# Will this change to a Trainium2 kernel pass its check?

The kernel runs 3 model parts in a row (unet, mamba780, pythia1b) on the 8 cores of one Trainium2 chip. It is written with Tile and Bass and kept as a source tree under src/, which a build step joins into one file. The check builds it, runs it in the instruction-level simulator with the race detector on, and compares the outputs with a reference. The source before the change passes.

## The change

~~~diff
--- a/src/common/project.py
+++ b/src/common/project.py
@@ -1,6 +1,6 @@
 from src.common.exchange import arrival
 ALL = range(10)
-def pieces(k, n, value, cut, width, products):
+def pieces(k, n, value, cut, width, products, aside=None):
     def part(product, chunks, a, b, first, last):
         bank, lhs, rhs, done = product
         for ch in chunks:
@@ -8,7 +8,9 @@
         if last and done is not None:
             mm.then_inc(done, 1)
     k.pe.wait_ge(arrival(k, n, "A"), value)
-    for p in products:
+    for i, p in enumerate(products):
+        if aside and aside[0] == i:
+            aside[1](k)
         part(p, range(8), 0, cut, True, False)
     k.pe.wait_ge(arrival(k, n, "F"), 2 * value)
     for p in products:
--- a/src/mamba/conv.py
+++ b/src/mamba/conv.py
@@ -1,8 +1,7 @@
 from src.common.kernel import ACT, ALU
 TAPS = (3, 4, 0, 1, 2)
 LEFT = 8
-PLACE = (1, 2, 0, 3, 4)
-READY = (2, 3, 1, 7, 8)
+READY = (5, 6, 4, 7, 8)
 def pad(k):
     k.dve.memset(k.sb["gT24"][:], 0.0)
     k.dve.memset(k.sb["uS"][:, :, 0:LEFT], 0.0).then_inc(k.sem("mc.dv"), 1)
@@ -13,7 +12,7 @@
     v.tensor_tensor(k.sb["uS"][:, x, LEFT : LEFT + 384], k.ps[1 + x][:, 0:384], k.sb["Rb"][:], ALU.mult).then_inc(k.sem("mc.dv"), 1)
 def taps(k, x):
     pe, s = k.pe, k.sb
-    pe.wait_ge(k.sem("mc.dv"), 2 + PLACE[x])
+    pe.wait_ge(k.sem("mc.dv"), 2 + x)
     for j in range(4):
         at = LEFT - 3 + j
         mm = pe.matmul(k.ps[1 + x][:, 0:384], s["dg"][:, 4 * TAPS[x] + j], s["uS"][:, x, at : at + 384], start=(j == 0), stop=(j == 3))
--- a/src/mamba/decay.py
+++ b/src/mamba/decay.py
@@ -5,8 +5,8 @@
     s, v, a, dv, ac = k.sb, k.dve, k.act, k.sem("md.dv"), k.sem("md.ac")
     a.wait_ge(k.sem("mp.dv"), 5)
     a.activation(s["na"][:], s["b18"][:, 6:12], ACT.Exp).then_inc(ac, 1)
-    v.wait_ge(k.sem("mj.pe"), 6)
-    v.wait_ge(k.sem("mn.pool"), 1)
+    v.wait_ge(k.sem("mj.pe"), 3)
+    v.wait_ge(k.sem("mn.ac"), 2)
     v.tensor_tensor(blocks(s["dx"][:]), blocks(bank[:, 0:18]), s["rst"][:].unsqueeze(2).to_broadcast([128, 3, 6]), ALU.mult).then_inc(dv, 1)
     v.wait_ge(dv, 1)
     v.tensor_tensor(blocks(s["dx"][:]), blocks(s["dx"][:]), s["b18"][:, 0:6].unsqueeze(1).to_broadcast([128, 3, 6]), ALU.add).then_inc(dv, 1)
@@ -39,13 +39,18 @@
     a.activation(s["er"][:], s["nrl"][:], ACT.Exp, scale=-1.0).then_inc(ac, 1)
     a.activation(s["de"][:], s["de"][:], ACT.Exp).then_inc(ac, 1)
     a.activation(s["et"][:], s["tot"][:], ACT.Exp).then_inc(ac, 1)
-def fades(k, g, bank):
+def factors(k):
+    s, v, dv = k.sb, k.dve, k.sem("md.dv")
+    v.wait_ge(k.sem("md.ac"), 7)
+    v.tensor_tensor(s["f2"][:], s["dt"][:, 0:12], s["de"][:, 0:12], ALU.mult).then_inc(dv, 1)
+    v.wait_ge(dv, 10)
+    v.tensor_tensor(s["f3"][:], s["f2"][:, 0:6], s["et"][:, 6:12], ALU.mult).then_inc(dv, 1)
+def fades(k, g, bank, sem, value):
     s, pe, a, fp, fa = k.sb, k.pe, k.act, k.sem("mf.pe"), k.sem("mf.ac")
     n = 4 if g < 4 else 2
     if g == 0:
-        pe.wait_ge(k.sem("md.dv"), 9)
-    elif g >= 2:
-        pe.wait_ge(fa, 4 * (g - 1))
+        pe.wait_ge(k.sem("md.dv"), 6)
+    pe.wait_ge(k.sem(sem), value)
     pe.matmul(bank[:, 0 : 128 * n], s["eye_bf"][:], s["mask4"][:, 0 : 128 * n], start=True, stop=False)
     for i in range(n):
         q = 4 * g + i
--- a/src/mamba/gate.py
+++ b/src/mamba/gate.py
@@ -1,20 +1,17 @@
 from src.common.kernel import ACT, ALU, BF
 from src.common.turn import columns, turn as turn_blocks
 from src.mamba.config import MINE
-def copy_z(k, c, bank):
+from src.mamba.ssd import CARRIED_DV, INSIDE
+def silu(k, c, bank):
     k.act.wait_ge(k.sem("mj.pe"), 11 - c)
-    k.act.wait_ge(k.sem("mn.pool"), 1)
-    k.act.activation(k.sb["sz"][:, c], bank[:, 0:MINE], ACT.Identity, scale=k.sb["rst"][:, c : c + 1]).then_inc(k.sem("mg.z"), 1)
-def silu(k, c):
-    k.act.wait_ge(k.sem("mg.z"), 3 - c)
-    k.act.activation(k.sb["sz"][:, c], k.sb["sz"][:, c], ACT.Silu).then_inc(k.sem("mg.ac"), 1)
+    k.act.activation(k.sb["sz"][:, c], bank[:, 0:MINE], ACT.Silu, scale=k.sb["rst"][:, c : c + 1]).then_inc(k.sem("mg.ac"), 1)
 def gate(k, c, bank):
     s, v, a = k.sb, k.dve, k.act
-    v.wait_ge(k.sem("ms.pe"), 10 - 2 * c)
+    v.wait_ge(k.sem("ms.pe"), INSIDE[c])
     v.wait_ge(k.sem("mg.ac"), 3 - c)
     y = bank[:, 0:MINE]
     if c:
-        v.wait_ge(k.sem("ms.dv"), 14 - c)
+        v.wait_ge(k.sem("ms.dv"), CARRIED_DV[c])
         v.tensor_tensor(s["ysum"][:, c - 1], y, s["ysum"][:, c - 1], ALU.add).then_inc(k.sem("mg.dv"), 1)
         v.wait_ge(k.sem("mg.dv"), 3 - c)
         y = s["ysum"][:, c - 1]
--- a/src/mamba/norm.py
+++ b/src/mamba/norm.py
@@ -1,9 +1,8 @@
 from src.common.exchange import arrival
 from src.common.kernel import ACT, ALU
-from src.common.roots import by_pool
 from src.mamba.config import CH, CHUNKS, EPS
 GATHER = 4
-SPLIT = (("mn.sqd", range(0, 6)), ("mn.sqa", range(6, 10)))
+SPLIT = (("mn.sqd", range(0, 7)), ("mn.sqa", range(7, 10)))
 def squares(k):
     y, sq = k.sb["yT"], k.sb["sq"]
     for eng in (k.dve, k.act):
@@ -23,11 +22,14 @@
     mm.then_inc(tp, 1)
     v.wait_ge(tp, 1)
     v.tensor_scalar(s["rst"][:], bank[:, 0:3], 1.0 / CH, EPS, ALU.mult, ALU.add).then_inc(dv, 1)
-    k.pool.wait_ge(dv, 1)
-    by_pool(k, s["rst"][:]).then_inc(k.sem("mn.pool"), 1)
+    a, ac, rst = k.act, k.sem("mn.ac"), s["rst"][:]
+    a.wait_ge(dv, 1)
+    a.activation(rst, rst, ACT.Ln).then_inc(ac, 1)
+    a.wait_ge(ac, 1)
+    a.activation(rst, rst, ACT.Exp, scale=-0.5).then_inc(ac, 1)
 def spread(k, bank):
     s, pe, tp = k.sb, k.pe, k.sem("mn.pe")
-    pe.wait_ge(k.sem("mn.pool"), 1)
+    pe.wait_ge(k.sem("mn.ac"), 2)
     for i in range(3):
         mm = pe.matmul(bank[:, 128 * i : 128 * i + 128], s["rst"][:, i : i + 1].to_broadcast([128, 128]), s["eye"][:])
     mm.then_inc(tp, 1)
--- a/src/mamba/plan.py
+++ b/src/mamba/plan.py
@@ -26,9 +26,10 @@
     ("gcol", (P, 17), F32), ("tapc", (P, 20), F32), ("b18", (P, 18), F32), ("skc", (P, 3), F32), ("rst", (P, 3), F32),
     ("dx", (P, 18), F32), ("dl", (P, 18), F32), ("dt", (P, 18), F32), ("da", (P, 18), F32), ("na", (P, 6), F32), ("nrl", (P, 18), F32),
     ("tot", (P, 18), F32), ("er", (P, 18), F32), ("de", (P, 18), F32), ("et", (P, 18), F32), ("ssq", (P, 3), F32),
-    ("rs", (96, 3), F32), ("rs24", (24, 1), F32), ("pickx", (P, 80), F32)])
+    ("rs", (96, 3), F32), ("rs24", (24, 1), F32), ("pickx", (P, 80), F32),
+    ("f2", (P, 12), F32), ("f3", (P, 6), F32)])
 PLAN += pack("UG", 12288, [("pb2", (P, CH), BF)])
-PLAN += pack("MA", 16992, [("rxs", (96, 3, 512), BF)])
+PLAN += pack("MA", 16992, [("rxs", (96, 3, 512), BF), ("vald3", (P, MINE), BF)])
 FIRST = UNET_LOADS
 L_U, L_UX, L_BC, L_BCX, L_Z, L_ZX, L_KP = range(FIRST, FIRST + 7)
 LOADS = FIRST + 7
--- a/src/mamba/proj.py
+++ b/src/mamba/proj.py
@@ -1,14 +1,16 @@
+from src.common.exchange import arrival
 from src.common.project import pieces, whole
 from src.mamba.config import BC, MINE, U
 from src.mamba.norm import GATHER
-def first(k, banks):
+def first(k, banks, aside):
     y, w = k.sb["yT"], k.sb["wub"]
     k.pe.wait_ge(k.sem("mp.w"), 14)
     pieces(k, GATHER, 48, 256, 384, [
-        (bank, lambda ch, at=at: w[:, ch, at : at + 128], lambda ch, a, b: y[:, ch, a:b], k.sem("mj.pe")) for bank, at in zip(banks, (U, BC, BC + 128))])
+        (bank, lambda ch, at=at: w[:, ch, at : at + 128], lambda ch, a, b: y[:, ch, a:b], k.sem("mj.pe")) for bank, at in zip(banks, (U, BC, BC + 128))], (2, aside))
 def dt(k, bank):
     y, w = k.sb["yT"], k.sb["wdt"]
-    k.pe.wait_ge(k.sem("un.y"), 4)
+    for piece, value in (("F", 96), ("B", 48)):
+        k.pe.wait_ge(arrival(k, GATHER, piece), value)
     k.pe.wait_ge(k.sem("mp.w"), 23)
     for i in range(3):
         whole(k, bank[:, 6 * i : 6 * i + 6], lambda ch: y[:, ch, 128 * i : 128 * i + 128], lambda ch: w[:, ch], k.sem("mj.pe"))
--- a/src/mamba/rows.py
+++ b/src/mamba/rows.py
@@ -3,7 +3,7 @@
 from src.common.roots import by_pool
 from src.mamba.config import CH, EPS, INNER, ROWS
 BLOCKS = (2, 1, 0)
-WHO = "ddadaaaaa"
+WHO = "ddaaaaaaa"
 def residual(k):
     s, p = k.sb, k.pool
     p.wait_ge(k.sem("un.y"), 4)
@@ -50,7 +50,7 @@
     eng.wait_ge(k.sem("mr.pe"), x + 1)
     (eng.copy if WHO[x] == "a" else eng.tensor_copy)(dst, bank[:]).then_inc(copied(k, x)[0], 1)
 def partial_send(k, j):
-    k.pool.wait_ge(k.sem("mg.r24"), 64)
+    k.pool.wait_ge(k.sem("mr.s"), 48)
     for x in range(3 * j, 3 * j + 3):
         k.pool.wait_ge(*copied(k, x))
     src = k.sb["pb"][:, j] if j < 2 else k.sb["pb2"][:]
--- a/src/mamba/ssd.py
+++ b/src/mamba/ssd.py
@@ -1,5 +1,8 @@
 from src.common.kernel import ALU, BF
 from src.mamba.config import HEAD, HEADS, MINE
+INSIDE, CARRIED_PE, CARRIED_DV = {2: 5, 1: 8, 0: 9}, {2: 6, 1: 10}, {2: 11, 1: 13}
+FIRST_DV = {2: 6, 1: 8, 0: 10}
+STATE_DV, STATE_PE, COPIED_DV = {2: 5, 1: 7}, {2: 4, 1: 7}, {2: 9, 1: 12}
 def heads(ap):
     return ap.rearrange("p (h e) -> p h e", h=HEADS)
 def over(col, c, n):
@@ -14,8 +17,8 @@
     a.wait_ge(k.sem("ms.pe"), 1)
     a.copy(s["link"][:], bank[:, 0:384]).then_inc(k.sem("ms.ac"), 1)
     v.wait_ge(k.sem("ms.ac"), 1)
-    for c in range(3):
-        v.wait_ge(k.sem("mf.ac"), 6 * c + 6)
+    v.wait_ge(k.sem("mf.ac"), 18)
+    for c in (2, 1, 0):
         e = s["E"][:, 6 * c : 6 * c + 6]
         v.tensor_tensor(e, e, s["link"][:, 128 * c : 128 * c + 128].unsqueeze(1).to_broadcast([128, HEADS, 128]), ALU.mult).then_inc(k.sem("ms.dv"), 1)
 def turn(k):
@@ -31,35 +34,37 @@
     for c in range(2):
         mm = pe.transpose(b5[:, 512 + 128 * c : 640 + 128 * c], s["putT"][:, 128 * c : 128 * c + 128], eye[:])
     mm.then_inc(sp, 1)
+def turned(k, c):
+    b4, b5 = k.ps[4][:].bitcast(BF), k.ps[5][:].bitcast(BF)
+    return heads(b4[:, 512 * c : 512 * c + 384] if c < 2 else b5[:, 0:384])
 def values(k):
     s, v, a, sp, dv = k.sb, k.dve, k.act, k.sem("ms.pe"), k.sem("ms.dv")
-    b4, b5 = k.ps[4][:].bitcast(BF), k.ps[5][:].bitcast(BF)
     a.wait_ge(sp, 3)
-    a.copy(s["put2"][:].rearrange("p c n -> p (c n)"), b5[:, 512:768]).then_inc(k.sem("ms.ac"), 1)
+    a.copy(s["put2"][:].rearrange("p c n -> p (c n)"), k.ps[5][:].bitcast(BF)[:, 512:768]).then_inc(k.sem("ms.ac"), 1)
     v.wait_ge(sp, 2)
-    for c in range(2):
-        v.tensor_tensor(heads(s["vald"][:, c]), heads(b4[:, 512 * c : 512 * c + 384]), over(s["dt"], c, HEAD), ALU.mult).then_inc(dv, 1)
-    v.wait_ge(k.sem("md.ac"), 7)
-    for c in range(2):
-        v.wait_ge(dv, 4 + c)
-        v.tensor_tensor(heads(s["vald2"][:, c]), heads(s["vald"][:, c]), over(s["de"], c, HEAD), ALU.mult).then_inc(dv, 1)
+    v.tensor_tensor(heads(s["vald3"][:]), turned(k, 0), over(s["f3"], 0, HEAD), ALU.mult).then_inc(dv, 1)
+    v.tensor_tensor(heads(s["vald2"][:, 1]), turned(k, 1), over(s["f2"], 1, HEAD), ALU.mult).then_inc(dv, 1)
     v.wait_ge(k.sem("ms.ac"), 2)
-    v.tensor_tensor(heads(s["vald"][:, 2]), heads(b5[:, 0:384]), over(s["dt"], 2, HEAD), ALU.mult).then_inc(dv, 1)
-def states(k, bank1, bank2):
-    s, pe, v, sp, dv = k.sb, k.pe, k.dve, k.sem("ms.pe"), k.sem("ms.dv")
-    pe.wait_ge(dv, 7)
+    v.tensor_tensor(heads(s["vald"][:, 2]), turned(k, 2), over(s["dt"], 2, HEAD), ALU.mult).then_inc(dv, 1)
+def late_values(k, c):
+    s, v, dv = k.sb, k.dve, k.sem("ms.dv")
+    if c == 1:
+        v.tensor_tensor(heads(s["vald2"][:, 0]), turned(k, 0), over(s["f2"], 0, HEAD), ALU.mult).then_inc(dv, 1)
+    v.tensor_tensor(heads(s["vald"][:, c]), turned(k, c), over(s["dt"], c, HEAD), ALU.mult).then_inc(dv, 1)
+def state(k, n, bank):
+    s, pe = k.sb, k.pe
+    pe.wait_ge(k.sem("ms.dv"), STATE_DV[n])
     pe.wait_ge(k.sem("ms.ac"), 2)
-    for c, bank in enumerate((bank1, bank2)):
-        pe.matmul(bank[:, 0:MINE], s["put2"][:, c], s["vald2"][:, c]).then_inc(sp, 1)
-    v.wait_ge(sp, 4)
-    v.tensor_copy(s["S1"][:], bank1[:, 0:MINE]).then_inc(dv, 1)
-    v.tensor_tensor(heads(s["Rb"][:]), heads(bank1[:, 0:MINE]), over(s["et"], 1, HEAD), ALU.mult).then_inc(dv, 1)
-    v.wait_ge(sp, 5)
-    v.wait_ge(dv, 10)
-    v.tensor_tensor(s["S2"][:], s["Rb"][:], bank2[:, 0:MINE], ALU.add).then_inc(dv, 1)
+    terms = ((0, s["vald3"][:]), (1, s["vald2"][:, 1])) if n == 2 else ((0, s["vald2"][:, 0]),)
+    for c, val in terms:
+        mm = pe.matmul(bank[:, 0:MINE], s["put2"][:, c], val, start=(c == 0), stop=(c == n - 1))
+    mm.then_inc(k.sem("ms.pe"), 1)
+def state_copy(k, n, bank):
+    k.dve.wait_ge(k.sem("ms.pe"), STATE_PE[n])
+    k.dve.tensor_copy(k.sb[f"S{n}"][:], bank[:, 0:MINE]).then_inc(k.sem("ms.dv"), 1)
 def inside(k, c, bank):
     s, pe = k.sb, k.pe
-    pe.wait_ge(k.sem("ms.dv"), 8)
+    pe.wait_ge(k.sem("ms.dv"), FIRST_DV[c])
     for m in range(3):
         pe.matmul(bank[:, 128 * m : 128 * m + 128], s["valT"][:, m, 128 * c : 128 * c + 128], s["dskip"][:, m], start=(m == 0), stop=False, skip_group_check=True)
     for h in range(HEADS):
@@ -67,12 +72,9 @@
                        start=False, stop=(h == HEADS - 1), skip_group_check=True)
     mm.then_inc(k.sem("ms.pe"), 1)
 def carried_pe(k, c, bank):
-    k.pe.wait_ge(k.sem("ms.dv"), 11)
-    k.pe.matmul(bank[:, 0:MINE], k.sb["getT"][:, 128 * c : 128 * c + 128], k.sb["S2" if c == 2 else "S1"][:]).then_inc(k.sem("ms.pe"), 1)
+    k.pe.wait_ge(k.sem("ms.dv"), COPIED_DV[c])
+    k.pe.matmul(bank[:, 0:MINE], k.sb["getT"][:, 128 * c : 128 * c + 128], k.sb[f"S{c}"][:]).then_inc(k.sem("ms.pe"), 1)
 def carried_dve(k, c, bank):
-    k.dve.wait_ge(k.sem("ms.pe"), 11 - 2 * c)
+    k.dve.wait_ge(k.sem("ms.pe"), CARRIED_PE[c])
     k.dve.tensor_tensor(heads(k.sb["ysum"][:, c - 1]), heads(bank[:, 0:MINE]), over(k.sb["er"], c, HEAD), ALU.mult).then_inc(k.sem("ms.dv"), 1)
-def carried(k, c, bank):
-    carried_pe(k, c, bank)
-    carried_dve(k, c, bank)
 
--- a/src/schedule.py
+++ b/src/schedule.py
@@ -68,115 +68,121 @@
 def mamba_layer(k, y0):
     b = k.ps
     k.pe.wait_ge(k.sem("pk.ac"), 6)
-    output.turn_rows(k)
     norm.squares(k)
-    proj.first(k, (b[3], b[1], b[2]))
-    proj.dt(k, b[0])
-    norm.sums(k, b[7])
+    output.turn_rows(k, b[5])
+    def aside(k):
+        proj.dt(k, b[0])
+        norm.sums(k, b[7])
+    proj.first(k, (b[3], b[1], b[2]), aside)
+    decay.steps(k, b[0])
+    norm.spread(k, b[6])
+    decay.cumulate(k, b[0])
+    decay.fades(k, 0, b[7], "mn.dv", 1)
+    decay.fades(k, 1, b[0], "md.dv", 8)
+    decay.fades(k, 2, b[6], "mn.dv", 2)
+    m_conv.pad(k)
+    for x in (0, 1, 2):
+        m_conv.scale(k, x)
+    decay.fades(k, 3, b[7], "mf.ac", 4)
+    decay.fades(k, 4, b[0], "mf.ac", 8)
+    decay.factors(k)
+    load_table(k, SILU)
     proj.channels(k, b[4], 128)
-    decay.steps(k, b[0])
+    for x in (0, 1):
+        m_conv.taps(k, x)
+        m_conv.activate(k, x)
+    m_conv.scale(k, 3)
+    k.pe.wait_ge(k.sem("un.y"), 4)
     proj.channels(k, b[5], 256)
-    decay.cumulate(k, b[0])
-    decay.fades(k, 0, b[7])
-    norm.spread(k, b[6])
-    m_conv.pad(k)
-    decay.fades(k, 1, b[0])
-    for x in (2, 0, 1, 3, 4):
-        m_conv.scale(k, x)
-    decay.fades(k, 2, b[7])
-    m_conv.taps(k, 0)
-    decay.fades(k, 3, b[0])
-    m_conv.taps(k, 1)
-    decay.fades(k, 4, b[7])
-    proj.gate(k, b[6], 2, "mn.dv", 2)
-    gate.copy_z(k, 2, b[6])
+    m_conv.scale(k, 4)
     k.pool.wait_ge(k.sem("mj.pe"), 6)
     rows.residual(k)
     output.send_rows(k, y0)
     stream.issue_by(k.pool, k.sem("w.qkv"), pythia.attention(k, "k"))
     rows.repeat(k)
+    k.pe.wait_ge(k.sem("mf.ac"), 16)
+    ssd.link(k, b[7])
     for x in (2, 3, 4):
         m_conv.taps(k, x)
-    load_table(k, SILU)
-    for x in range(5):
         m_conv.activate(k, x)
-    ssd.link(k, b[7])
-    proj.gate(k, b[6], 1, "mg.z", 1)
-    gate.copy_z(k, 1, b[6])
     ssd.turn(k)
     ssd.values(k)
-    k.pe.wait_ge(k.sem("mf.ac"), 16)
-    proj.gate(k, b[6], 0, "mg.z", 2)
-    gate.copy_z(k, 0, b[6])
-    gate.silu(k, 2)
-    k.pe.wait_ge(k.sem("mf.ac"), 18)
-    ssd.states(k, b[7], b[0])
-    for c in (1, 0):
-        gate.silu(k, c)
-    ssd.inside(k, 2, b[4])
-    rows.spread(k, 0, b[1])
-    rows.spread(k, 1, b[2])
-    ssd.carried(k, 2, b[7])
-    gate.gate(k, 2, b[4])
+    proj.gate(k, b[6], 2, "mf.ac", 12)
+    gate.silu(k, 2, b[6])
+    ssd.late_values(k, 1)
+    ssd.state(k, 2, b[0])
+    ssd.state_copy(k, 2, b[0])
+    ssd.inside(k, 2, b[1])
+    ssd.late_values(k, 0)
+    ssd.carried_pe(k, 2, b[2])
+    ssd.carried_dve(k, 2, b[2])
+    ssd.state(k, 1, b[3])
     ssd.inside(k, 1, b[5])
+    ssd.inside(k, 0, b[4])
+    gate.gate(k, 2, b[1])
+    ssd.state_copy(k, 1, b[3])
+    rows.spread(k, 0, b[2], (k.sem("ms.dv"), 11))
+    gate.turn(k, 2, b[6])
+    m_output.partial24(k, b[7])
     ssd.carried_pe(k, 1, b[0])
-    ssd.inside(k, 0, b[3])
-    rows.spread(k, 2, b[1], (k.sem("mr.rx"), 1))
-    gate.turn(k, 2, b[6])
+    k.pe.wait_ge(k.sem("mg.dv"), 1)
+    k.pe.wait_ge(k.sem("mr.rx"), 1)
+    m_output.residual_rows(k, b[1], b[2])
+    proj.gate(k, b[3], 1, "ms.dv", 12)
+    gate.silu(k, 1, b[3])
     ssd.carried_dve(k, 1, b[0])
-    m_output.partial24(k, b[7])
-    k.pe.wait_ge(k.sem("mg.t"), 2)
-    k.pe.wait_ge(k.sem("ms.dv"), 13)
-    m_output.residual_rows(k, b[4], b[6])
     gate.gate(k, 1, b[5])
-    rows.partial_pe(k, 0, b[7], (k.sem("mo.p24"), 1))
-    rows.partial_pe(k, 1, b[5], (k.sem("mg.dv"), 2))
+    m_output.residual_turn(k, b[2])
+    proj.gate(k, b[6], 0, "mg.t", 2)
+    gate.silu(k, 0, b[6])
+    gate.turn(k, 1, b[3])
+    gate.gate(k, 0, b[4])
+    rows.spread(k, 1, b[7], (k.sem("mo.p24"), 1))
+    rows.spread(k, 2, b[1], (k.sem("mo.x"), 3))
+    rows.partial_pe(k, 0, b[0], (k.sem("ms.dv"), 13))
+    rows.copy(k, 0, b[0])
+    gate.turn(k, 0, b[6])
+    load_table(k, SQRT)
+    rows.squares_send(k)
+    rows.partial_pe(k, 1, b[7], (k.sem("mr.rx"), 2))
+    rows.copy(k, 1, b[7])
     p_prep.gains(k)
-    rows.copy(k, 0, b[7])
-    rows.copy(k, 1, b[5])
-    m_output.residual_turn(k, b[0])
-    gate.turn(k, 1, b[1])
-    gate.gate(k, 0, b[3])
-    rows.partial_pe(k, 2, b[4], (k.sem("mo.x"), 3))
-    gate.turn(k, 0, b[2])
-    rows.copy(k, 2, b[4])
-    rows.squares_send(k)
-    rows.partial_pe(k, 3, b[0], (k.sem("mo.x"), 4))
-    rows.copy(k, 3, b[0])
-    load_table(k, SQRT)
-    rows.partial_pe(k, 4, b[3], (k.sem("mg.out"), 3))
-    rows.copy(k, 4, b[3])
 def pythia_layer(k, y1):
     b = k.ps
-    k.sp.wait_ge(k.sem("mo.xp"), 1)
+    k.sp.wait_ge(k.sem("mj.pe"), 11)
     k.sp.wait_ge(k.sem("mg.r24"), 64)
     stream.issue(k, pythia.L_PO, pythia.out(k) + pythia.down(k, 1))
+    k.pe.wait_ge(k.sem("mg.t"), 4)
     m_output.sum24(k, b[6])
+    rows.partial_pe(k, 2, b[2], (k.sem("mo.x"), 4))
+    rows.copy(k, 2, b[2])
+    rows.partial_pe(k, 3, b[5], (k.sem("mg.dv"), 2))
+    rows.copy(k, 3, b[5])
     rows.partial_send(k, 0)
-    rows.partial_pe(k, 5, b[1], (k.sem("mg.t"), 3))
-    rows.copy(k, 5, b[1])
-    rows.partial_send(k, 1)
     p_norm.mean(k, b[6][:, 312:336])
-    rows.partial_pe(k, 6, b[2], (k.sem("mg.t"), 4))
-    rows.copy(k, 6, b[2])
+    rows.partial_pe(k, 4, b[1], (k.sem("mr.rx"), 3))
+    rows.copy(k, 4, b[1])
     rows.squares_scale(k)
     p_norm.variance(k, b[6][:, 336:360])
     load_table(k, EXP)
-    rows.partial_pe(k, 7, b[7], rows.copied(k, 0))
-    rows.partial_pe(k, 8, b[5], rows.copied(k, 1))
+    rows.partial_pe(k, 5, b[3], (k.sem("mg.t"), 3))
+    rows.copy(k, 5, b[3])
+    rows.partial_send(k, 1)
+    rows.partial_pe(k, 6, b[7], rows.copied(k, 1))
+    rows.copy(k, 6, b[7])
+    rows.partial_pe(k, 7, b[0], rows.copied(k, 0))
+    rows.copy(k, 7, b[0])
     p_norm.affine(k, 0, "ha")
     p_norm.affine(k, 1, "hm")
     p_output.begin(k)
-    k.pe.wait_ge(*rows.copied(k, 2))
     for i, out in enumerate((b[4][:, 0:48], b[4][:, 48:96], b[6][:, 0:48])):
         p_qkv.project(k, i, out)
-    rows.copy(k, 7, b[7])
-    rows.copy(k, 8, b[5])
+    rows.partial_pe(k, 8, b[2], rows.copied(k, 2))
+    rows.copy(k, 8, b[2])
     rows.partial_send(k, 2)
     on_rank0_wait(k, "un.rows", GAIN, "y0.ok")
-    k.pe.wait_ge(*rows.copied(k, 3))
+    k.pe.wait_ge(*rows.copied(k, 7))
     p_qkv.finish(k, b[4][:, 0:96], b[6][:, 0:48], b[0])
-    k.pe.wait_ge(*rows.copied(k, 5))
     p_attention.scores(k, b[3], b[1])
     p_attention.softmax(k, b[1])
     ffn.up(k, b[0], range(0, 4))
--- a/src/unet/output.py
+++ b/src/unet/output.py
@@ -13,9 +13,9 @@
     v.wait_ge(o, 2)
     v.scalar_tensor_tensor(s["x1"][:], k.ps[3][:, 0:128], vec[:, BO, 1:2], s["xn1"][:], ALU.add, ALU.add).then_inc(y, 1)
     gather160(k, 4, s["yT"], s["x0"][:, 0:384], s["x1"], CUT, y, 2)
-def turn_rows(k):
+def turn_rows(k, bank):
     pe, v, s, o, y = k.pe, k.dve, k.sb, k.sem("un.o"), k.sem("un.y")
-    bank = k.ps[0][:].bitcast(BF)
+    bank = bank[:].bitcast(BF)
     pe.wait_ge(y, 2)
     turn(k, zip(columns(bank, 5), [*columns(s["x0"][:], 4), s["x1"][:]])).then_inc(o, 1)
     v.wait_ge(o, 3)
~~~

## Review

The diff reorders the whole mamba layer in src/schedule.py, moves PSUM banks, and adds the tiles vald3, f2 and f3 in src/mamba/plan.py. The first question is where these tiles lie in memory: which pack calls stand in src/mamba/plan.py, at which offsets, and which tiles surround MA and the block of f2 and f3?

~~~text
$ cat -n src/mamba/plan.py | sed -n '1,60p'
1	from concourse import bass
2	from src.common.arena import pack
3	from src.common.kernel import BF, F32, P
4	from src.mamba.config import BC, CH, CHUNKS, EXTRA, HEADS, LAST, MINE, ROWS, U, WIDTH
5	from src.unet.plan import LOADS as UNET_LOADS
6	KC = CHUNKS + EXTRA
7	PLAN = pack("CONST", 4096, [("tri", (P, 128), F32), ("ones_f", (P, 128), F32), ("mask4", (P, 512), BF), ("mask_f", (P, 512), F32)])
8	PLAN += pack("MW", 0, [("wub", (P, KC, WIDTH), BF), ("wz", (P, KC, MINE), BF), ("wdt", (P, KC, HEADS), BF)])
9	PLAN += pack("CONST", 1632, [("tri_bf", (P, 128), BF), ("dah", (P, 18), BF), ("dal", (P, 18), BF), ("gT24", (P, 3, 32), BF)])
10	PLAN += pack("MO", 0, [("wor", (P, 3, CH), BF)])
11	PLAN += pack("UG", 0, [("rx", (ROWS, 3, CH), BF), ("r24", (96, 2, CH), BF), ("link", (P, 384), BF), ("put2", (P, 2, 128), BF), ("pb", (P, 2, CH), BF),
12	                       ("ssg24", (LAST, 8), F32), ("ssr", (96, 8, 3), F32)])
13	PLAN += pack("UG", 9216, [("yb", (P, 3, 512), BF)])
14	PLAN += pack("UG", 15360, [("p24", (96, 512), BF)])
15	PLAN += pack("MA", 7680, [("rb", (P, 3, CH), BF)])
16	PLAN += pack("UA", 6400, [
17	    ("E", (P, 18, 128), BF), ("vald", (P, 3, MINE), BF), ("vald2", (P, 2, MINE), BF), ("S1", (P, MINE), BF), ("S2", (P, MINE), BF),
18	    ("ysum", (P, 2, MINE), F32)])
19	PLAN += pack("UA", 19456, [("wcol", (P, 10), BF), ("pick", (P, 80), BF)])
20	PLAN += pack("UA", 2560, [("xrow", (LAST, CH), BF), ("xres", (P, 12, LAST), BF)])
21	PLAN += pack("MA", 0, [("sq", (P, CHUNKS, 384), BF)])
22	PLAN += pack("MA", 0, [("sz", (P, 3, MINE), BF), ("mg", (P, 3, MINE), BF), ("gT", (P, 3, 384), BF), ("sqj", (P, MINE), BF)])
23	PLAN += pack("MA", 7680, [("Rb", (P, 384), F32), ("uS", (P, 5, 392), BF), ("valT", (P, 3, 384), BF), ("putT", (P, 384), BF), ("getT", (P, 384), BF)])
24	PLAN += pack("MA", 16992, [
25	    ("dg", (P, 20, 128), BF), ("dskip", (P, 3, 128), BF), ("mvrow", (17, 128), BF), ("trow", (4, 640), BF), ("brow3", (1, 18), BF),
26	    ("gcol", (P, 17), F32), ("tapc", (P, 20), F32), ("b18", (P, 18), F32), ("skc", (P, 3), F32), ("rst", (P, 3), F32),
27	    ("dx", (P, 18), F32), ("dl", (P, 18), F32), ("dt", (P, 18), F32), ("da", (P, 18), F32), ("na", (P, 6), F32), ("nrl", (P, 18), F32),
28	    ("tot", (P, 18), F32), ("er", (P, 18), F32), ("de", (P, 18), F32), ("et", (P, 18), F32), ("ssq", (P, 3), F32),
29	    ("rs", (96, 3), F32), ("rs24", (24, 1), F32), ("pickx", (P, 80), F32)])
30	PLAN += pack("UG", 12288, [("pb2", (P, CH), BF)])
31	PLAN += pack("MA", 16992, [("rxs", (96, 3, 512), BF)])
32	FIRST = UNET_LOADS
33	L_U, L_UX, L_BC, L_BCX, L_Z, L_ZX, L_KP = range(FIRST, FIRST + 7)
34	LOADS = FIRST + 7
35	def _rows(dst, src):
36	    by = src.rearrange("(r q) n -> r q n", q=160)
37	    return [(dst[:, 0:8], src.rearrange("(r q) n -> q r n", q=160)[0:128])] + [(dst[:, 8 + h], by[:, 128 + h : 160 : 2]) for h in range(2)]
38	def _extra(dst, src):
39	    last = src[1408:1440].rearrange("(c h) n -> c h n", h=2)
40	    return [(dst[:, 10], src[1280:1408]), (dst[0:96, 11], src[1440:1536]), (dst[0:16, 12:14], last)]
41	def loads(k):
42	    wub, w = k.sb["wub"], {x: k.ins[f"mamba780_w_{x}"] for x in "zu"}
43	    mine = w["u"][:, bass.ds(k.rank(k.sp) * MINE, MINE)]
44	    out = []
45	    for dst, src in ((wub[:, :, U:BC], mine), (wub[:, :, BC:WIDTH], w["u"][:, 3072:3328]), (k.sb["wz"], w["z"])):
46	        out += [_rows(dst, src[0:1280]), _extra(dst, src)]
47	    return out
48	def dt_loads(k):
49	    dst, src = k.sb["wdt"], k.ins["mamba780_w_dt"]
50	    return _rows(dst, src[0:1280]) + _extra(dst, src)
51	def output_loads(k):
52	    by = k.ins["mamba780_w_o"].rearrange("(m p) n -> p m n", p=128)
53	    return [(k.sb["wor"][:, m], by[:, m]) for m in range(3)]
54	def vectors(k):
55	    s, ins = k.sb, {x: k.ins[f"mamba780_{x}"] for x in ("g_a", "taps", "dt_bias", "a_log", "skip", "g_o")}
56	    g, r = ins["g_a"], s["mvrow"]
57	    by = g[0:1280].rearrange("(r q) -> r q", q=160)
58	    out = [(r[0:8, :], by[:, 0:128], False)]
59	    out += [(r[8 + h : 9 + h, :].rearrange("o (r c) -> o r c", r=8), by[:, 128 + h : 160 : 2].unsqueeze(0), True) for h in range(2)]
60	    out += [(r[10:11, :], g[1280:1408].unsqueeze(0), False), (r[11:12, 0:96], g[1440:1536].unsqueeze(0), False)]
~~~

Lines 24 to 32 of the changed src/mamba/plan.py put vald3 at MA 16992 behind the 3072 bytes of rxs, thus on dg blocks 12 to 14, and f2 and f3 behind pickx. First hazards: overwrite of dg, and the end of MA. Which other packs lie there?

~~~text
$ grep -rnE 'pack\(|ARENA|"MA"|def pack|"MW"|^ +at |^ +off|assert|%|//' src
src/mamba/rows.py:40:    s, pe, i, n = k.sb, k.pe, BLOCKS[x // 3], x % 3
src/mamba/rows.py:41:    for wait in ((k.sem("mg.t"), 2 + x // 3), *waits):
src/mamba/rows.py:47:    j, n = x // 3, x % 3
src/mamba/plan.py:7:PLAN = pack("CONST", 4096, [("tri", (P, 128), F32), ("ones_f", (P, 128), F32), ("mask4", (P, 512), BF), ("mask_f", (P, 512), F32)])
src/mamba/plan.py:8:PLAN += pack("MW", 0, [("wub", (P, KC, WIDTH), BF), ("wz", (P, KC, MINE), BF), ("wdt", (P, KC, HEADS), BF)])
src/mamba/plan.py:9:PLAN += pack("CONST", 1632, [("tri_bf", (P, 128), BF), ("dah", (P, 18), BF), ("dal", (P, 18), BF), ("gT24", (P, 3, 32), BF)])
src/mamba/plan.py:10:PLAN += pack("MO", 0, [("wor", (P, 3, CH), BF)])
src/mamba/plan.py:11:PLAN += pack("UG", 0, [("rx", (ROWS, 3, CH), BF), ("r24", (96, 2, CH), BF), ("link", (P, 384), BF), ("put2", (P, 2, 128), BF), ("pb", (P, 2, CH), BF),
src/mamba/plan.py:13:PLAN += pack("UG", 9216, [("yb", (P, 3, 512), BF)])
src/mamba/plan.py:14:PLAN += pack("UG", 15360, [("p24", (96, 512), BF)])
src/mamba/plan.py:15:PLAN += pack("MA", 7680, [("rb", (P, 3, CH), BF)])
src/mamba/plan.py:16:PLAN += pack("UA", 6400, [
src/mamba/plan.py:19:PLAN += pack("UA", 19456, [("wcol", (P, 10), BF), ("pick", (P, 80), BF)])
src/mamba/plan.py:20:PLAN += pack("UA", 2560, [("xrow", (LAST, CH), BF), ("xres", (P, 12, LAST), BF)])
src/mamba/plan.py:21:PLAN += pack("MA", 0, [("sq", (P, CHUNKS, 384), BF)])
src/mamba/plan.py:22:PLAN += pack("MA", 0, [("sz", (P, 3, MINE), BF), ("mg", (P, 3, MINE), BF), ("gT", (P, 3, 384), BF), ("sqj", (P, MINE), BF)])
src/mamba/plan.py:23:PLAN += pack("MA", 7680, [("Rb", (P, 384), F32), ("uS", (P, 5, 392), BF), ("valT", (P, 3, 384), BF), ("putT", (P, 384), BF), ("getT", (P, 384), BF)])
src/mamba/plan.py:24:PLAN += pack("MA", 16992, [
src/mamba/plan.py:30:PLAN += pack("UG", 12288, [("pb2", (P, CH), BF)])
src/mamba/plan.py:31:PLAN += pack("MA", 16992, [("rxs", (96, 3, 512), BF)])
src/mamba/conv.py:18:        at = LEFT - 3 + j
src/pythia/config.py:2:CHUNKS = CH // 128
src/pythia/config.py:4:UP = FF // 8 // 128
src/pythia/output.py:16:    pe.wait_ge(ring(k, L_PO), TURN * (L_PO // RING + 1))
src/pythia/output.py:22:        pe.wait_ge(ring(k, load), TURN * (load // RING + 1))
src/pythia/plan.py:5:PLAN = pack("PK", 0, [("kT", (P, 2, TOK, 128), BF), ("pwq", (P, CHUNKS, HEAD), BF), ("pwk", (P, CHUNKS, HEAD), BF), ("pwv", (P, CHUNKS, HEAD), BF),
src/pythia/plan.py:7:PLAN += pack("MA", 0, [("kp", (P, TOK, HEAD), BF)])
src/pythia/plan.py:8:PLAN += pack("UW", 0, [("wup", (P, CHUNKS, 128 * UP), BF)])
src/pythia/plan.py:9:PLAN += [("wdown", (P, UP, 2048), BF, "MW", 0), ("pwo", (P, 2, 2048), BF, "MW", 32768)]
src/pythia/plan.py:10:PLAN += pack("SPARE", 3584, [("prow", (NROWS, 128), BF), ("pcol", (P, NROWS), F32), ("rot", (64, 64), BF)])
src/pythia/plan.py:11:PLAN += pack("UA", 1280, [("y2row", (TOK, 2048), BF)])
src/pythia/plan.py:12:PLAN += pack("UA", 6400, [
src/pythia/plan.py:18:PLAN += pack("MA", 0, [("rv", (P, 8, 2 * TOK), F32), ("po", (P, CHUNKS, TOK), F32), ("ysl", (P, 2, TOK), F32),
src/pythia/attention.py:50:    pe.wait_ge(ring(k, L_VP), TURN * (L_VP // RING + 1))
src/pythia/ffn.py:9:        pe.wait_ge(ring(k, load), TURN * (load // RING + 1))
src/pythia/qkv.py:20:    assert B_K == B_Q + 2
src/pythia/prep.py:9:    at = 0
src/pythia/prep.py:12:        at += n
src/pythia/prep.py:32:    pe.wait_ge(ring(k, L_KP), TURN * (L_KP // RING + 1))
src/pythia/prep.py:34:        m, b0, bank = g // 3, 8 * (g % 3), banks[g % 2][:].bitcast(BF)
(74 lines in all)
~~~

Line 9 of src/pythia/plan.py lays wdown at MW 0, over wub, wz and wdt, and pwo at MW 32768, while pythia_layer now starts that load at mj.pe 11 instead of mo.xp 1. Lines 18 and 7 there reuse MA; the limits stayed open. From the import in src/mamba/plan.py: what bases, sizes and alignment does the arena give?

~~~text
$ cat -n src/common/arena.py | sed -n '1,60p'
1	from contextlib import contextmanager
2	from src.common.kernel import BF, F32, P
3	BASE, END = 16640, 229344
4	SIZES = dict(CONST=8192, UW=33280, UG=23040, UA=19968, MO=9216, PK=49152, MA=27648, MW=29696, YT=7680, SPARE=4832)
5	START, _at = {}, BASE
6	for _name, _size in SIZES.items():
7	    START[_name] = _at
8	    _at += _size
9	assert _at <= END and not any(x % 256 for x in START.values()), START
10	def pack(region, byte, tensors):
11	    rows = []
12	    for name, shape, dtype in tensors:
13	        size = 2 if dtype == BF else 4
14	        for n in shape[1:]:
15	            size *= n
16	        rows.append((name, shape, dtype, region, byte))
17	        byte += (size + 31) // 32 * 32
18	    assert byte <= SIZES[region], (region, name, byte)
19	    return rows
20	def place(k, plan):
21	    for name, shape, dtype, region, byte in plan:
22	        k.sb[name] = k.nc.alloc_sbuf_tensor_at(name, list(shape), dtype, offset=START[region] + byte)
23	def banks(k):
24	    for i in range(8):
25	        k.ps[i] = k.nc.alloc_psum_tensor(f"bank{i}", [P, 512], F32)
26	@contextmanager
27	def section(k, name, ready=(), engines=("pe", "act", "dve", "pool", "sp")):
28	    k.sb.touched, k.ps.touched, done = frozenset(), frozenset(), {}
29	    with k.tc.tile_critical(name=name, done=done):
30	        yield
31	        tiles = [t[:] for t in (*(k.sb[n] for n in sorted(k.sb.touched)), *(k.ps[i] for i in sorted(k.ps.touched)))]
32	        for e in engines:
33	            fin = k.sem(f"{name}.{e}")
34	            getattr(k, e).nop().then_inc(fin, 1)
35	            done[(fin, 1)] = tiles
36	        for sem, tensors in ready:
37	            done[(k.sem(sem), 1)] = [t[:] for t in tensors]
~~~

The changed schedule must be compared with the old order: what is issued around mamba_layer before the change?

~~~text
$ cat -n src/schedule.py | sed -n '1,80p'
1	from concourse import mybir
2	from src.common import arena, stream
3	from src.common.exchange import GAIN, PIECES, arrival, on_rank0_wait, sends_done
4	from src.common.kernel import BF
5	from src.common.warm import warm
6	from src.common.tables import EXP, GELU, SILU, SQRT, load_table
7	from src.mamba import conv as m_conv, decay, gate, norm, output as m_output, plan as mamba, prep, proj, rows, ssd
8	from src.pythia import attention as p_attention, ffn, norm as p_norm, output as p_output, plan as pythia, prep as p_prep, qkv as p_qkv
9	from src.unet import attention, conv, load, output, plan as unet
10	from src.unet.config import TAPS
11	def after_sends(k, n, *engs):
12	    for eng in engs:
13	        eng.wait_ge(k.sem(f"agl{n}"), PIECES)
14	def after_gather(k, n, *engs):
15	    for eng in engs:
16	        eng.wait_ge(arrival(k, n, "B"), 16 * (n // 2 + 1))
17	def unet_layer(k):
18	    load.dmas(k)
19	    stream.issue(k, unet.L_C1, unet.taps(k, 1, TAPS[:2]))
20	    q, key = unet.query_key(k, "q"), unet.query_key(k, "k")
21	    load.turn(k)
22	    prep.columns_begin(k)
23	    rows.squares_begin(k)
24	    prep.masks(k)
25	    conv.block1(k)
26	    load.late_dmas(k)
27	    after_gather(k, 0, k.act)
28	    stream.issue_by(k.act, k.sem("w.mo"), mamba.output_loads(k))
29	    prep.dmas(k)
30	    warm(k, 27, k.ps[7])
31	    conv.convolve1(k)
32	    after_gather(k, 0, k.sp)
33	    stream.issue(k, unet.L_C2, unet.taps(k, 2, TAPS) + q[:1])
34	    conv.block2(k)
35	    after_sends(k, 1, k.sp, k.act)
36	    stream.issue(k, unet.L_K, key[:1] + q[1:] + key[1:])
37	    stream.issue_by(k.act, k.sem("w.v"), unet.value(k))
38	    stream.issue_by(k.act, k.sem("w.o"), unet.out(k))
39	    warm(k, 25, k.ps[0])
40	    conv.convolve2(k)
41	    after_sends(k, 1, k.pool)
42	    stream.issue_by(k.pool, k.sem("w.qkv"), pythia.attention(k, "q"))
43	    conv.block3(k)
44	    after_gather(k, 2, k.sp)
45	    stream.issue(k, mamba.L_U, mamba.loads(k))
46	    stream.issue(k, pythia.L_KP, pythia.early(k))
47	    after_gather(k, 2, k.pool)
48	    stream.issue_by(k.pool, k.sem("w.dt"), mamba.dt_loads(k))
49	    stream.issue_by(k.pool, k.sem("w.qkv"), pythia.attention(k, "v"))
50	    prep.columns(k, k.ps[7])
51	    prep.diagonals(k)
52	    warm(k, 24, k.ps[5])
53	    attention.run(k, p_prep.dmas)
54	    conv.send(k, 3, "gB")
55	    prep.gains(k)
56	    k.pe.wait_ge(k.sem("un.h"), 8)
57	    warm(k, 14, k.ps[5])
58	    output.project(k)
59	    prep.late_gains(k)
60	    p_prep.columns(k, k.ps[5])
61	    p_prep.keys(k, (k.ps[0], k.ps[1]), k.ps[7])
62	def mamba_stream(k, y0):
63	    after_gather(k, 4, k.sp)
64	    stream.issue(k, pythia.L_VP, pythia.values(k) + pythia.up(k, 0) + pythia.up(k, 1))
65	    output.own_rows(k, y0)
66	    k.sp.wait_ge(k.sem("mj.pe"), 8)
67	    stream.issue(k, pythia.L_DN0, pythia.down(k, 0))
68	def mamba_layer(k, y0):
69	    b = k.ps
70	    k.pe.wait_ge(k.sem("pk.ac"), 6)
71	    output.turn_rows(k)
72	    norm.squares(k)
73	    proj.first(k, (b[3], b[1], b[2]))
74	    proj.dt(k, b[0])
75	    norm.sums(k, b[7])
76	    proj.channels(k, b[4], 128)
77	    decay.steps(k, b[0])
78	    proj.channels(k, b[5], 256)
79	    decay.cumulate(k, b[0])
80	    decay.fades(k, 0, b[7])
~~~

Arena lines 4 to 19 close placement: with 32-byte rounding f3 stays inside MA's 27648 bytes, and MW's 29696 bytes end below pwo's 32768, so wdown and pwo spill over YT and SPARE. Schedule lines 66 and 67 keep down(k, 0) on mj.pe 8. Which instructions read yT behind mo.xp, in the m_output calls of the diff?

~~~text
$ cat -n src/mamba/output.py | sed -n '1,75p'
1	from src.common.exchange import to_all
2	from src.common.kernel import ALU, AXIS, BF
3	from src.common.roots import by_act
4	from src.common.turn import columns, turn
5	from src.mamba.config import EPS, INNER, LAST
6	def residual_rows(k, bank_a, bank_b):
7	    s, a = k.sb, k.act
8	    wide, fold, x = bank_a[:].bitcast(BF), bank_b[:].bitcast(BF), s["xrow"]
9	    rows = columns(wide[0:LAST], 8) + columns(fold[0:LAST], 2)
10	    turn(k, [(dst, s["yT"][:, ch, 384 - LAST : 384]) for ch, dst in enumerate(rows)]).then_inc(k.sem("mo.xp"), 1)
11	    by = x[:, 0:1280].rearrange("p (r q) -> p r q", q=160)
12	    a.wait_ge(k.sem("mo.xp"), 1)
13	    a.copy(by[:, :, 0:128], wide[0:LAST, 0:1024].rearrange("p (r q) -> p r q", q=128))
14	    for h in range(2):
15	        a.copy(by[:, :, 128 + h : 160 : 2], fold[0:LAST, 128 * h : 128 * h + 128].rearrange("p (r c) -> p r c", r=8)).then_inc(k.sem("mo.x"), 1)
16	    a.wait_ge(k.sem("mo.x"), 2)
17	    a.copy(x[:, 1280:1536], x[:, 0:256]).then_inc(k.sem("mo.x"), 1)
18	def residual_turn(k, bank):
19	    s, pe, a, x = k.sb, k.pe, k.act, k.sb["xrow"]
20	    turned = bank[:].bitcast(BF)[:, 0 : 12 * LAST]
21	    pe.wait_ge(k.sem("mo.x"), 3)
22	    turn(k, zip(columns(turned, 12, LAST), columns(x[:], 12))).then_inc(k.sem("mo.xp"), 1)
23	    a.wait_ge(k.sem("mo.xp"), 2)
24	    a.copy(s["xres"][:].rearrange("p c t -> p (c t)"), turned).then_inc(k.sem("mo.x"), 1)
25	def partial24(k, bank):
26	    s, pe, a, p = k.sb, k.pe, k.act, k.pool
27	    pe.wait_ge(k.sem("w.mo"), 16 * 3)
28	    pe.wait_ge(k.sem("mg.t"), 1)
29	    for m in range(3):
30	        for n in range(3):
31	            mm = pe.matmul(bank[32 * n : 32 * n + 32, :], s["gT24"][:, m], s["wor"][:, m, 512 * n : 512 * n + 512], start=(m == 0), stop=(m == 2),
32	                           tile_position=(0, 32 * n))
33	    mm.then_inc(k.sem("mo.pe24"), 1)
34	    a.wait_ge(k.sem("mo.pe24"), 1)
35	    a.copy(s["p24"][:], bank[0:96, :]).then_inc(k.sem("mo.p24"), 1)
36	    here, sent = k.sem("mg.r24"), k.sem("mg.l")
37	    p.wait_ge(k.sem("mg.sq"), 1)
38	    to_all(k, s["ssg24"][:].unsqueeze(2), s["ssq"][128 - LAST : 128, 2:3], "R p i -> S p R i", here, sent)
39	    p.wait_ge(k.sem("mo.p24"), 1)
40	    for n in range(3):
41	        to_all(k, s["r24"][:, :, 512 * n : 512 * n + 512], s["p24"][32 * n : 32 * n + LAST, :], "R (h a) c -> S (R a) h c", here, sent, h=2)
42	def sum24(k, bank):
43	    s, pe, v, dv = k.sb, k.pe, k.dve, k.sem("mo.dv24")
44	    bank_s = bank[:, 12 * LAST : 13 * LAST]
45	    pe.wait_ge(k.sem("mg.r24"), 64)
46	    for ch in range(12):
47	        for h in range(2):
48	            mm = pe.matmul(bank[:, LAST * ch : LAST * ch + LAST], s["r24"][:, h, 128 * ch : 128 * ch + 128], s["pick"][0:96, 32 + 24 * h : 56 + 24 * h],
49	                           start=(h == 0), stop=(h == 1))
50	    mm.then_inc(k.sem("mo.pe24"), 1)
51	    v.wait_ge(k.sem("mg.r24"), 64)
52	    v.tensor_reduce(s["rs24"][:], s["ssg24"][:], AXIS.X, ALU.add).then_inc(dv, 1)
53	    v.wait_ge(dv, 1)
54	    v.tensor_scalar(s["dgs"][:], s["eye"][0:LAST, 0:LAST], s["rs24"][:], None, ALU.mult).then_inc(dv, 1)
55	    pe.wait_ge(dv, 2)
56	    pe.matmul(bank_s, s["ones_f"][0:LAST, :], s["dgs"][:]).then_inc(k.sem("mo.pe24"), 1)
57	    v.wait_ge(k.sem("mo.pe24"), 3)
58	    v.tensor_scalar(s["rsb"][:], bank_s, 1.0 / INNER, EPS, ALU.mult, ALU.add).then_inc(dv, 1)
59	    by_act(k, s["rsb"][:], dv, 3, k.sem("mo.rs"), 1)
60	    v.wait_ge(dv, 4)
61	    y = bank[:, 0 : 12 * LAST].rearrange("p (c t) -> p c t", t=LAST)
62	    v.tensor_tensor(s["xf"][:], y, s["rsb"][:].unsqueeze(1).to_broadcast([128, 12, LAST]), ALU.mult).then_inc(dv, 1)
63	    v.wait_ge(dv, 5)
64	    v.wait_ge(k.sem("mo.x"), 4)
65	    v.tensor_tensor(s["xT"][:, 0:12], s["xf"][:], s["xres"][:], ALU.add).then_inc(dv, 1)
~~~

The yT reader in these lines is PE's turn at line 10, ahead of gate 0 on PE, so mj.pe 11 covers it. Line 45 keeps PE on mg.r24. Next from the diff, WHO, copied() and partial_send, which traded mg.r24 64 for mr.s 48: who feeds mr.s, and what do the sends overwrite remotely?

~~~text
$ cat -n src/mamba/rows.py | sed -n '1,80p'
1	from src.common.exchange import GAIN, deal, on_rank0_wait, to_rank0
2	from src.common.kernel import ALU, AXIS
3	from src.common.roots import by_pool
4	from src.mamba.config import CH, EPS, INNER, ROWS
5	BLOCKS = (2, 1, 0)
6	WHO = "ddadaaaaa"
7	def residual(k):
8	    s, p = k.sb, k.pool
9	    p.wait_ge(k.sem("un.y"), 4)
10	    deal(k, s["rx"][:, :, 0:1280], s["xt"][:, 0:3], "R (S a) i c -> S a i (R c)", k.sem("mr.x"), k.sem("mg.l"))
11	def repeat(k):
12	    k.pool.wait_ge(k.sem("mr.x"), 16)
13	    k.pool.tensor_copy(k.sb["rx"][:, :, 1280:CH], k.sb["rx"][:, :, 0:256]).then_inc(k.sem("mr.dup"), 1)
14	def spread(k, j, bank, *waits):
15	    s, i = k.sb, BLOCKS[j]
16	    for wait in ((k.sem("mr.dup"), 1), *waits):
17	        k.pe.wait_ge(*wait)
18	    for n in range(3):
19	        mm = k.pe.matmul(bank[32 * n : 32 * n + 32, :], s["eye_bf"][0:ROWS, 0:32], s["rx"][:, i, 512 * n : 512 * n + 512], tile_position=(0, 32 * n))
20	    mm.then_inc(k.sem("mr.sp"), 1)
21	    k.act.wait_ge(k.sem("mr.sp"), j + 1)
22	    k.act.copy(s["rxs"][:, i], bank[0:96, :]).then_inc(k.sem("mr.rx"), 1)
23	def squares_begin(k):
24	    k.pool.memset(k.sb["ssr"][:], 1.0)
25	def squares_send(k):
26	    k.pool.wait_ge(k.sem("mg.sq"), 3)
27	    for n in range(3):
28	        deal(k, k.sb["ssr"][32 * n : 32 * n + ROWS], k.sb["ssq"][:], "R (S a) i -> S a R i", k.sem("mr.s"), k.sem("mg.l"))
29	def squares_scale(k):
30	    v, dv, rs = k.dve, k.sem("mr.dv"), k.sb["rs"][:]
31	    v.wait_ge(k.sem("mr.s"), 48)
32	    v.tensor_reduce(rs, k.sb["ssr"][:].rearrange("p r i -> p i r"), AXIS.X, ALU.add).then_inc(dv, 1)
33	    v.wait_ge(dv, 1)
34	    v.tensor_scalar(rs, rs, 1.0 / INNER, EPS, ALU.mult, ALU.add).then_inc(dv, 1)
35	    k.pool.wait_ge(dv, 2)
36	    by_pool(k, rs).then_inc(k.sem("mr.pool"), 1)
37	def copied(k, x):
38	    return k.sem(f"mr.e{WHO[x]}"), WHO[: x + 1].count(WHO[x])
39	def partial_pe(k, x, bank, *waits):
40	    s, pe, i, n = k.sb, k.pe, BLOCKS[x // 3], x % 3
41	    for wait in ((k.sem("mg.t"), 2 + x // 3), *waits):
42	        pe.wait_ge(*wait)
43	    for m in range(3):
44	        mm = pe.matmul(bank[:], s["gT"][:, m, 128 * i : 128 * i + 128], s["wor"][:, m, 512 * n : 512 * n + 512], start=(m == 0), stop=(m == 2))
45	    mm.then_inc(k.sem("mr.pe"), 1)
46	def copy(k, x, bank):
47	    j, n = x // 3, x % 3
48	    eng = {"a": k.act, "d": k.dve}[WHO[x]]
49	    dst = (k.sb["pb"][:, j] if j < 2 else k.sb["pb2"][:])[:, 512 * n : 512 * n + 512]
50	    eng.wait_ge(k.sem("mr.pe"), x + 1)
51	    (eng.copy if WHO[x] == "a" else eng.tensor_copy)(dst, bank[:]).then_inc(copied(k, x)[0], 1)
52	def partial_send(k, j):
53	    k.pool.wait_ge(k.sem("mg.r24"), 64)
54	    for x in range(3 * j, 3 * j + 3):
55	        k.pool.wait_ge(*copied(k, x))
56	    src = k.sb["pb"][:, j] if j < 2 else k.sb["pb2"][:]
57	    deal(k, k.sb["rb"][:, BLOCKS[j]], src, "R (S a) c -> S (R a) c", k.sem(f"mr.r{j}"), k.sem("mr.l"))
58	def finish(k, j, bank, *waits):
59	    s, pe, v, i = k.sb, k.pe, k.dve, BLOCKS[j]
60	    for wait in ((k.sem(f"mr.r{j}"), 16), *waits):
61	        pe.wait_ge(*wait)
62	    for n in range(3):
63	        mm = pe.matmul(bank[32 * n : 32 * n + 32, :], s["pick"][:, 0:32], s["rb"][:, i, 512 * n : 512 * n + 512], tile_position=(0, 32 * n))
64	    mm.then_inc(k.sem("mr.fin"), 1)
65	    for wait in ((k.sem("mr.fin"), j + 1), (k.sem("mr.pool"), 1), (k.sem("mr.rx"), 3)):
66	        v.wait_ge(*wait)
67	    v.scalar_tensor_tensor(s["yb"][0:96, i], bank[0:96, :], s["rs"][:, i : i + 1], s["rxs"][:, i], ALU.mult, ALU.add).then_inc(k.sem("mr.y"), 1)
68	def send(k, dram, j):
69	    out = dram.rearrange("(s a) c -> s a c", s=8)
70	    def moves(r):
71	        return [(out[r, :, 512 * n : 512 * n + 512], k.sb["yb"][32 * n : 32 * n + ROWS, BLOCKS[j]]) for n in range(3)]
72	    k.pool.wait_ge(k.sem("mr.y"), j + 1)
73	    k.act.wait_ge(k.sem("mr.y"), j + 1)
74	    for dst, src in moves(0):
75	        k.act.dma_start(out=dst, in_=src).then_inc(k.sem(f"mo.own{j}"), 16)
76	    to_rank0(k, moves, f"mo.rows{j}")
77	def stored(k, j):
78	    k.pool.wait_ge(k.sem(f"mo.own{j}"), 48)
79	    on_rank0_wait(k, f"mo.rows{j}", GAIN, f"y1.{j}")
~~~

Line 28 sends mr.s after mg.sq 3; the rb slice for block 2 covers getT, so gate's order must stand behind it. New lines must also still reach every old waiter. Which places in src hold mn.pool, mg.z, mc.ac, mc.dv, mj.pe or un.y?

~~~text
$ grep -rnE '"mn\.(pool|ac|dv|sqd|sqa)"|"mg\.(z|dv)"|"mc\.|"mj\.pe"|"un\.y"|"SPARE"|"YT"|rb\.by_pool|"pk\.ac"|un\.o"' src
src/mamba/proj.py:8:        (bank, lambda ch, at=at: w[:, ch, at : at + 128], lambda ch, a, b: y[:, ch, a:b], k.sem("mj.pe")) for bank, at in zip(banks, (U, BC, BC + 128))])
src/mamba/proj.py:11:    k.pe.wait_ge(k.sem("un.y"), 4)
src/mamba/proj.py:14:        whole(k, bank[:, 6 * i : 6 * i + 6], lambda ch: y[:, ch, 128 * i : 128 * i + 128], lambda ch: w[:, ch], k.sem("mj.pe"))
src/mamba/proj.py:16:    whole(k, bank[:, 0:384], lambda ch: k.sb["wub"][:, ch, U + at : U + at + 128], lambda ch: k.sb["yT"][:, ch], k.sem("mj.pe"))
src/mamba/proj.py:20:    whole(k, bank[:, 0:MINE], lambda ch: y[:, ch, 128 * i : 128 * i + 128], lambda ch: w[:, ch], k.sem("mj.pe"))
src/mamba/norm.py:6:SPLIT = (("mn.sqd", range(0, 6)), ("mn.sqa", range(6, 10)))
src/mamba/norm.py:13:        k.dve.tensor_tensor(sq[:, ch], y[:, ch], y[:, ch], ALU.mult).then_inc(k.sem("mn.sqd"), 1)
src/mamba/norm.py:15:        k.act.activation(sq[:, ch], y[:, ch], ACT.Square).then_inc(k.sem("mn.sqa"), 1)
src/mamba/norm.py:17:    s, pe, v, tp, dv = k.sb, k.pe, k.dve, k.sem("mn.pe"), k.sem("mn.dv")
src/mamba/norm.py:27:    by_pool(k, s["rst"][:]).then_inc(k.sem("mn.pool"), 1)
src/mamba/norm.py:30:    pe.wait_ge(k.sem("mn.pool"), 1)
src/mamba/norm.py:35:    k.dve.tensor_copy(s["Rb"][:], bank[:, 0:384]).then_inc(k.sem("mn.dv"), 1)
src/mamba/decay.py:8:    v.wait_ge(k.sem("mj.pe"), 6)
src/mamba/decay.py:9:    v.wait_ge(k.sem("mn.pool"), 1)
src/mamba/rows.py:9:    p.wait_ge(k.sem("un.y"), 4)
src/mamba/gate.py:5:    k.act.wait_ge(k.sem("mj.pe"), 11 - c)
src/mamba/gate.py:6:    k.act.wait_ge(k.sem("mn.pool"), 1)
src/mamba/gate.py:7:    k.act.activation(k.sb["sz"][:, c], bank[:, 0:MINE], ACT.Identity, scale=k.sb["rst"][:, c : c + 1]).then_inc(k.sem("mg.z"), 1)
src/mamba/gate.py:9:    k.act.wait_ge(k.sem("mg.z"), 3 - c)
src/mamba/gate.py:18:        v.tensor_tensor(s["ysum"][:, c - 1], y, s["ysum"][:, c - 1], ALU.add).then_inc(k.sem("mg.dv"), 1)
src/mamba/gate.py:19:        v.wait_ge(k.sem("mg.dv"), 3 - c)
src/mamba/conv.py:8:    k.dve.memset(k.sb["uS"][:, :, 0:LEFT], 0.0).then_inc(k.sem("mc.dv"), 1)
src/mamba/conv.py:11:    v.wait_ge(k.sem("mn.dv"), 2)
src/mamba/conv.py:12:    v.wait_ge(k.sem("mj.pe"), READY[x])
src/mamba/conv.py:13:    v.tensor_tensor(k.sb["uS"][:, x, LEFT : LEFT + 384], k.ps[1 + x][:, 0:384], k.sb["Rb"][:], ALU.mult).then_inc(k.sem("mc.dv"), 1)
src/mamba/conv.py:16:    pe.wait_ge(k.sem("mc.dv"), 2 + PLACE[x])
src/mamba/conv.py:20:    mm.then_inc(k.sem("mc.pe"), 1)
src/mamba/conv.py:24:    a.wait_ge(k.sem("mc.pe"), 1 + x)
src/mamba/conv.py:25:    a.activation(out, k.ps[1 + x][:, 0:384], ACT.Silu).then_inc(k.sem("mc.ac"), 1)
src/mamba/ssd.py:9:    pe.wait_ge(k.sem("mc.ac"), 2)
src/mamba/ssd.py:24:    pe.wait_ge(k.sem("mc.ac"), 5)
src/pythia/plan.py:10:PLAN += pack("SPARE", 3584, [("prow", (NROWS, 128), BF), ("pcol", (P, NROWS), F32), ("rot", (64, 64), BF)])
src/pythia/attention.py:10:    pe.wait_ge(k.sem("pk.ac"), 6)
src/pythia/prep.py:31:    s, pe, a, kp, ka = k.sb, k.pe, k.act, k.sem("pk.pe"), k.sem("pk.ac")
src/schedule.py:66:    k.sp.wait_ge(k.sem("mj.pe"), 8)
src/schedule.py:70:    k.pe.wait_ge(k.sem("pk.ac"), 6)
src/schedule.py:91:    proj.gate(k, b[6], 2, "mn.dv", 2)
src/schedule.py:93:    k.pool.wait_ge(k.sem("mj.pe"), 6)
src/schedule.py:104:    proj.gate(k, b[6], 1, "mg.z", 1)
src/schedule.py:109:    proj.gate(k, b[6], 0, "mg.z", 2)
(46 lines in all)
~~~

From the decay hunk, where fades 0 now waits for md.dv 6 and not 9: which step increments md.dv to 6 and 8, and which of nrl, dah, dal and bank 0 do the fades need?

~~~text
$ cat -n src/mamba/decay.py | sed -n '1,65p'
1	from src.common.kernel import ACT, ALU
2	def blocks(ap):
3	    return ap.rearrange("p (c h) -> p c h", c=3)
4	def steps(k, bank):
5	    s, v, a, dv, ac = k.sb, k.dve, k.act, k.sem("md.dv"), k.sem("md.ac")
6	    a.wait_ge(k.sem("mp.dv"), 5)
7	    a.activation(s["na"][:], s["b18"][:, 6:12], ACT.Exp).then_inc(ac, 1)
8	    v.wait_ge(k.sem("mj.pe"), 6)
9	    v.wait_ge(k.sem("mn.pool"), 1)
10	    v.tensor_tensor(blocks(s["dx"][:]), blocks(bank[:, 0:18]), s["rst"][:].unsqueeze(2).to_broadcast([128, 3, 6]), ALU.mult).then_inc(dv, 1)
11	    v.wait_ge(dv, 1)
12	    v.tensor_tensor(blocks(s["dx"][:]), blocks(s["dx"][:]), s["b18"][:, 0:6].unsqueeze(1).to_broadcast([128, 3, 6]), ALU.add).then_inc(dv, 1)
13	    a.wait_ge(dv, 2)
14	    a.activation(s["dl"][:], s["dx"][:], ACT.Abs).then_inc(ac, 1)
15	    a.wait_ge(ac, 2)
16	    a.activation(s["dl"][:], s["dl"][:], ACT.Exp, scale=-1.0).then_inc(ac, 1)
17	    a.wait_ge(ac, 3)
18	    a.activation(s["dl"][:], s["dl"][:], ACT.Ln, bias=1.0).then_inc(ac, 1)
19	    v.wait_ge(ac, 4)
20	    v.scalar_tensor_tensor(s["dt"][:], s["dx"][:], 0.0, s["dl"][:], ALU.max, ALU.add).then_inc(dv, 1)
21	    v.wait_ge(dv, 3)
22	    na = s["na"][:].unsqueeze(1).to_broadcast([128, 3, 6])
23	    v.scalar_tensor_tensor(blocks(s["da"][:]), blocks(s["dt"][:]), -1.0, na, ALU.mult, ALU.mult).then_inc(dv, 1)
24	    v.wait_ge(dv, 4)
25	    v.tensor_copy(s["dah"][:], s["da"][:]).then_inc(dv, 1)
26	    v.wait_ge(dv, 5)
27	    v.tensor_tensor(s["dal"][:], s["da"][:], s["dah"][:], ALU.subtract).then_inc(dv, 1)
28	def cumulate(k, bank):
29	    s, pe, v, a, dv, ac = k.sb, k.pe, k.dve, k.act, k.sem("md.dv"), k.sem("md.ac")
30	    pe.wait_ge(dv, 4)
31	    pe.matmul(bank[:, 0:18], s["tri"][:], s["da"][:])
32	    pe.matmul(bank[:, 18:36], s["ones_f"][:], s["da"][:]).then_inc(k.sem("md.pe"), 1)
33	    v.wait_ge(k.sem("md.pe"), 1)
34	    v.tensor_scalar(s["nrl"][:], bank[:, 0:18], -1.0, None, ALU.mult).then_inc(dv, 1)
35	    v.tensor_copy(s["tot"][:], bank[:, 18:36]).then_inc(dv, 1)
36	    v.wait_ge(dv, 8)
37	    v.tensor_tensor(s["de"][:], s["tot"][:], s["nrl"][:], ALU.add).then_inc(dv, 1)
38	    a.wait_ge(dv, 9)
39	    a.activation(s["er"][:], s["nrl"][:], ACT.Exp, scale=-1.0).then_inc(ac, 1)
40	    a.activation(s["de"][:], s["de"][:], ACT.Exp).then_inc(ac, 1)
41	    a.activation(s["et"][:], s["tot"][:], ACT.Exp).then_inc(ac, 1)
42	def fades(k, g, bank):
43	    s, pe, a, fp, fa = k.sb, k.pe, k.act, k.sem("mf.pe"), k.sem("mf.ac")
44	    n = 4 if g < 4 else 2
45	    if g == 0:
46	        pe.wait_ge(k.sem("md.dv"), 9)
47	    elif g >= 2:
48	        pe.wait_ge(fa, 4 * (g - 1))
49	    pe.matmul(bank[:, 0 : 128 * n], s["eye_bf"][:], s["mask4"][:, 0 : 128 * n], start=True, stop=False)
50	    for i in range(n):
51	        q = 4 * g + i
52	        for term in ("dah", "dal"):
53	            mm = pe.matmul(bank[:, 128 * i : 128 * i + 128], s[term][:, q : q + 1].to_broadcast([128, 128]), s["tri_bf"][:], start=False,
54	                           stop=(i == n - 1 and term == "dal"))
55	    mm.then_inc(fp, 1)
56	    a.wait_ge(fp, g + 1)
57	    for i in range(n):
58	        q = 4 * g + i
59	        a.activation(s["E"][:, q], bank[:, 128 * i : 128 * i + 128], ACT.Exp, bias=s["nrl"][:, q : q + 1]).then_inc(fa, 1)
~~~

Decay lines 27, 34 to 38 and 59 show that md.dv 6 finishes dal, md.dv 8 the bank 0 copies, and ACT's wait at 38 precedes ACT's nrl reads. In src/unet/output.py, where turn_rows is now given bank 5: who counts un.y?

~~~text
$ grep -rnE '"SPARE"|"YT"|"UA"|"UG"|"xt"|"un\.y"|, y, |\(y, |y, 2|o, 3|ps\[[0-9]\]|"yT"|def ' src/unet/output.py
6:def project(k):
7:    v, s, o, y, g, w, vec = k.dve, k.sb, k.sem("un.o"), k.sem("un.y"), k.sb["gB"], k.sb["wo"], k.sb["vec"]
9:    pieces(k, 3, 32, CUT, 512, [(k.ps[2], lambda ch: w[:, ch, 0:128], lambda ch, a, b: g[:, ch, a:b], o)])
10:    folded(k, k.ps[3], lambda ch: w[:, ch, 128:160], lambda ch, j: g[:, ch, 128 * j : 128 * j + 128], o)
12:    v.scalar_tensor_tensor(s["x0"][:], k.ps[2][:], vec[:, BO, 0:1], s["xn0"][:], ALU.add, ALU.add).then_inc(y, 1)
14:    v.scalar_tensor_tensor(s["x1"][:], k.ps[3][:, 0:128], vec[:, BO, 1:2], s["xn1"][:], ALU.add, ALU.add).then_inc(y, 1)
15:    gather160(k, 4, s["yT"], s["x0"][:, 0:384], s["x1"], CUT, y, 2)
16:def turn_rows(k):
17:    pe, v, s, o, y = k.pe, k.dve, k.sb, k.sem("un.o"), k.sem("un.y")
18:    bank = k.ps[0][:].bitcast(BF)
19:    pe.wait_ge(y, 2)
21:    v.wait_ge(o, 3)
22:    v.tensor_copy(s["xt"][:, :, 0:128], bank[:, 0:512].rearrange("p (i c) -> p i c", i=4)).then_inc(y, 1)
23:    v.tensor_copy(s["xt"][:, :, 128:160], bank[:, 512:640].rearrange("p (j c) -> p j c", j=4)).then_inc(y, 1)
24:def rows_view(dram):
26:def own_rows(k, dram):
27:    k.sp.wait_ge(k.sem("un.y"), 4)
28:    k.sp.dma_start(out=rows_view(dram)[:, :, 0:MINE], in_=k.sb["xt"][:]).then_inc(k.sem("un.own"), 16)
29:def send_rows(k, dram):
30:    k.pool.wait_ge(k.sem("un.y"), 4)
31:    to_rank0(k, lambda r: [(rows_view(dram)[:, :, MINE * r : MINE * r + MINE], k.sb["xt"][:])], "un.rows")
~~~

The banks of the copies that end the diff are open: rows.copy 8 reads bank 2 and copy 7 bank 0. Which calls after softmax in src/schedule.py take banks 2, 5, 7 and 0 next, and behind what waits?

~~~text
$ cat -n src/schedule.py | sed -n '146,225p'
146	    load_table(k, SQRT)
147	    rows.partial_pe(k, 4, b[3], (k.sem("mg.out"), 3))
148	    rows.copy(k, 4, b[3])
149	def pythia_layer(k, y1):
150	    b = k.ps
151	    k.sp.wait_ge(k.sem("mo.xp"), 1)
152	    k.sp.wait_ge(k.sem("mg.r24"), 64)
153	    stream.issue(k, pythia.L_PO, pythia.out(k) + pythia.down(k, 1))
154	    m_output.sum24(k, b[6])
155	    rows.partial_send(k, 0)
156	    rows.partial_pe(k, 5, b[1], (k.sem("mg.t"), 3))
157	    rows.copy(k, 5, b[1])
158	    rows.partial_send(k, 1)
159	    p_norm.mean(k, b[6][:, 312:336])
160	    rows.partial_pe(k, 6, b[2], (k.sem("mg.t"), 4))
161	    rows.copy(k, 6, b[2])
162	    rows.squares_scale(k)
163	    p_norm.variance(k, b[6][:, 336:360])
164	    load_table(k, EXP)
165	    rows.partial_pe(k, 7, b[7], rows.copied(k, 0))
166	    rows.partial_pe(k, 8, b[5], rows.copied(k, 1))
167	    p_norm.affine(k, 0, "ha")
168	    p_norm.affine(k, 1, "hm")
169	    p_output.begin(k)
170	    k.pe.wait_ge(*rows.copied(k, 2))
171	    for i, out in enumerate((b[4][:, 0:48], b[4][:, 48:96], b[6][:, 0:48])):
172	        p_qkv.project(k, i, out)
173	    rows.copy(k, 7, b[7])
174	    rows.copy(k, 8, b[5])
175	    rows.partial_send(k, 2)
176	    on_rank0_wait(k, "un.rows", GAIN, "y0.ok")
177	    k.pe.wait_ge(*rows.copied(k, 3))
178	    p_qkv.finish(k, b[4][:, 0:96], b[6][:, 0:48], b[0])
179	    k.pe.wait_ge(*rows.copied(k, 5))
180	    p_attention.scores(k, b[3], b[1])
181	    p_attention.softmax(k, b[1])
182	    ffn.up(k, b[0], range(0, 4))
183	    k.pe.wait_ge(k.sem("pq.dv"), 3)
184	    p_attention.turn(k, b[3], b[4])
185	    p_attention.mix(k, b[6])
186	    ffn.up(k, b[0], range(4, 8))
187	    load_table(k, GELU)
188	    ffn.gelu(k, b[0])
189	    for j, bank in ((0, b[2]), (1, b[7])):
190	        rows.finish(k, j, bank, rows.copied(k, 8))
191	        rows.send(k, y1[j], j)
192	    p_output.partial(k, b[1])
193	    p_output.send(k, b[1])
194	def last_rows(k, y1):
195	    b = k.ps
196	    rows.finish(k, 2, b[5])
197	    rows.send(k, y1[2], 2)
198	    p_output.reduce_dve(k)
199	    rows.stored(k, 0)
200	    rows.stored(k, 1)
201	    p_output.rows(k, b[0])
202	    rows.stored(k, 2)
203	    k.pool.wait_ge(k.sem("po.y"), 16)
204	    for n in range(5):
205	        k.pool.wait_ge(k.sem(f"agl{n}"), PIECES)
206	    k.pool.wait_ge(k.sem("mg.l"), 16 * 10)
207	    k.pool.wait_ge(k.sem("mr.l"), 16 * 3)
208	    sends_done(k, 4)
209	def store(k, out, dram):
210	    with k.tc.If(k.rank(k.sp) == 0):
211	        k.nc.sync.dma_start(out=out, in_=dram)
212	def run(k):
213	    arena.place(k, unet.PLAN)
214	    arena.place(k, mamba.PLAN)
215	    arena.place(k, pythia.PLAN)
216	    arena.banks(k)
217	    y0 = k.nc.dram_tensor("y0_rows", [512, 1280], BF)
218	    y1 = [k.nc.dram_tensor(f"y1_rows{j}", [128, 1536], BF) for j in range(3)]
219	    with arena.section(k, "unet"):
220	        unet_layer(k)
221	    with arena.section(k, "mamba", [("y0.ok", [y0]), *((f"y1.{j}", [y1[j]]) for j in range(3))]):
222	        mamba_stream(k, y0)
223	        mamba_layer(k, y0)
224	        pythia_layer(k, y1)
225	        last_rows(k, y1)
~~~

Line 22 of src/unet/output.py counts un.y after DVE's bank copy, so the un.y 4 wait before channels on bank 5 covers it. Schedule line 190 waits copied 8 for banks 2 and 7; line 196 takes bank 5 last. Open: which tiles lie in UA and SPARE, and which pk count stands before turn_rows?

~~~text
$ grep -rnE '^ {4,}\("[a-zA-Z0-9]+", \(|pack\("(UA|SPARE|YT)"|"(UA|SPARE|YT)", [0-9]|"pk\.|def (columns|keys|gains)\(' src
src/mamba/plan.py:12:                       ("ssg24", (LAST, 8), F32), ("ssr", (96, 8, 3), F32)])
src/mamba/plan.py:16:PLAN += pack("UA", 6400, [
src/mamba/plan.py:17:    ("E", (P, 18, 128), BF), ("vald", (P, 3, MINE), BF), ("vald2", (P, 2, MINE), BF), ("S1", (P, MINE), BF), ("S2", (P, MINE), BF),
src/mamba/plan.py:18:    ("ysum", (P, 2, MINE), F32)])
src/mamba/plan.py:19:PLAN += pack("UA", 19456, [("wcol", (P, 10), BF), ("pick", (P, 80), BF)])
src/mamba/plan.py:20:PLAN += pack("UA", 2560, [("xrow", (LAST, CH), BF), ("xres", (P, 12, LAST), BF)])
src/mamba/plan.py:25:    ("dg", (P, 20, 128), BF), ("dskip", (P, 3, 128), BF), ("mvrow", (17, 128), BF), ("trow", (4, 640), BF), ("brow3", (1, 18), BF),
src/mamba/plan.py:26:    ("gcol", (P, 17), F32), ("tapc", (P, 20), F32), ("b18", (P, 18), F32), ("skc", (P, 3), F32), ("rst", (P, 3), F32),
src/mamba/plan.py:27:    ("dx", (P, 18), F32), ("dl", (P, 18), F32), ("dt", (P, 18), F32), ("da", (P, 18), F32), ("na", (P, 6), F32), ("nrl", (P, 18), F32),
src/mamba/plan.py:28:    ("tot", (P, 18), F32), ("er", (P, 18), F32), ("de", (P, 18), F32), ("et", (P, 18), F32), ("ssq", (P, 3), F32),
src/mamba/plan.py:29:    ("rs", (96, 3), F32), ("rs24", (24, 1), F32), ("pickx", (P, 80), F32)])
src/mamba/prep.py:26:def columns(k, bank):
src/mamba/prep.py:68:def gains(k):
src/pythia/plan.py:6:                      ("vp", (P, TOK, HEAD), BF)])
src/pythia/plan.py:10:PLAN += pack("SPARE", 3584, [("prow", (NROWS, 128), BF), ("pcol", (P, NROWS), F32), ("rot", (64, 64), BF)])
src/pythia/plan.py:11:PLAN += pack("UA", 1280, [("y2row", (TOK, 2048), BF)])
src/pythia/plan.py:12:PLAN += pack("UA", 6400, [
src/pythia/plan.py:13:    ("xT", (P, CHUNKS, TOK), BF), ("ha", (P, CHUNKS, TOK), BF), ("hm", (P, CHUNKS, TOK), BF), ("pgain", (P, 4, CHUNKS, TOK), BF), ("pt1", (P, CHUNKS, TOK), BF),
src/pythia/plan.py:14:    ("xf", (P, OWN, TOK), F32), ("xsq", (P, OWN, TOK), BF), ("xh", (P, OWN, TOK), BF), ("rsb", (P, TOK), F32), ("lnm", (P, TOK), F32), ("lnr", (P, TOK), F32),
src/pythia/plan.py:15:    ("dgs", (TOK, TOK), F32), ("qk", (P, 2, 2, TOK), BF), ("vT", (P, 2, TOK), F32), ("prod", (P, 2, TOK), F32), ("sS", (P, TOK), F32),
src/pythia/plan.py:16:    ("pe1", (TOK, 130), BF), ("pT", (P, TOK), BF), ("dg2", (TOK, 2, TOK), F32), ("rp", (P, 2, TOK), F32), ("mixT", (P, 2, TOK), BF),
src/pythia/plan.py:17:    ("upb", (P, UP, TOK), F32), ("hid", (P, UP, TOK), BF), ("eye8", (P, 128), BF)])
src/pythia/plan.py:19:                          ("y2s", (TOK, HEAD), BF), ("smx", (TOK, 4), F32)])
src/pythia/attention.py:10:    pe.wait_ge(k.sem("pk.ac"), 6)
src/pythia/prep.py:16:def columns(k, bank):
src/pythia/prep.py:30:def keys(k, banks, spare):
src/pythia/prep.py:31:    s, pe, a, kp, ka = k.sb, k.pe, k.act, k.sem("pk.pe"), k.sem("pk.ac")
src/pythia/prep.py:43:def gains(k):
src/schedule.py:70:    k.pe.wait_ge(k.sem("pk.ac"), 6)
src/common/turn.py:7:def columns(ap, count, width=128):
src/unet/plan.py:5:    ("eye", (P, 128), F32, "CONST", 0),
src/unet/plan.py:6:    ("groups", (P, 512), BF, "CONST", 512),
src/unet/plan.py:7:    ("groups_f", (P, 512), F32, "UA", 14944),
src/unet/plan.py:10:    ("wc1", (P, CHUNKS, 3, MINE), BF, "UW", 0),
src/unet/plan.py:11:    ("wc2", (P, CHUNKS, 3, MINE), BF, "UW", 9600),
src/unet/plan.py:12:    ("wq", (P, CHUNKS, 192), BF, "UW", 19200),
src/unet/plan.py:13:    ("wk", (P, CHUNKS, 192), BF, "UW", 23040),
src/unet/plan.py:14:    ("wv", (P, CHUNKS, MINE), BF, "UW", 26880),
src/unet/plan.py:15:    ("wo", (P, CHUNKS, MINE), BF, "UW", 30080),
src/unet/plan.py:16:    ("gA", (P, CHUNKS, POS), BF, "UG", 0),
(76 lines in all)
~~~

In the gate hunk: who increments mg.dv, mg.sq and mg.t, and does mg.sq 3 stand behind inside 0 and carried_pe 1 as partial_send needs?

~~~text
$ cat -n src/mamba/gate.py | sed -n '1,60p'
1	from src.common.kernel import ACT, ALU, BF
2	from src.common.turn import columns, turn as turn_blocks
3	from src.mamba.config import MINE
4	def copy_z(k, c, bank):
5	    k.act.wait_ge(k.sem("mj.pe"), 11 - c)
6	    k.act.wait_ge(k.sem("mn.pool"), 1)
7	    k.act.activation(k.sb["sz"][:, c], bank[:, 0:MINE], ACT.Identity, scale=k.sb["rst"][:, c : c + 1]).then_inc(k.sem("mg.z"), 1)
8	def silu(k, c):
9	    k.act.wait_ge(k.sem("mg.z"), 3 - c)
10	    k.act.activation(k.sb["sz"][:, c], k.sb["sz"][:, c], ACT.Silu).then_inc(k.sem("mg.ac"), 1)
11	def gate(k, c, bank):
12	    s, v, a = k.sb, k.dve, k.act
13	    v.wait_ge(k.sem("ms.pe"), 10 - 2 * c)
14	    v.wait_ge(k.sem("mg.ac"), 3 - c)
15	    y = bank[:, 0:MINE]
16	    if c:
17	        v.wait_ge(k.sem("ms.dv"), 14 - c)
18	        v.tensor_tensor(s["ysum"][:, c - 1], y, s["ysum"][:, c - 1], ALU.add).then_inc(k.sem("mg.dv"), 1)
19	        v.wait_ge(k.sem("mg.dv"), 3 - c)
20	        y = s["ysum"][:, c - 1]
21	    v.tensor_tensor(s["mg"][:, c], y, s["sz"][:, c], ALU.mult).then_inc(k.sem("mg.out"), 1)
22	    a.wait_ge(k.sem("mg.out"), 3 - c)
23	    if c < 2:
24	        a.wait_ge(k.sem("mg.sq"), 2 - c)
25	    a.activation(s["sqj"][:], s["mg"][:, c], ACT.Square, accum_out=s["ssq"][:, c : c + 1]).then_inc(k.sem("mg.sq"), 1)
26	def turn(k, c, bank):
27	    s, pe, v, n = k.sb, k.pe, k.dve, 3 - c
28	    b = bank[:].bitcast(BF)
29	    pe.wait_ge(k.sem("mg.out"), n)
30	    turn_blocks(k, zip(columns(b, 3), columns(s["mg"][:, c], 3))).then_inc(k.sem("mg.pe"), 1)
31	    v.wait_ge(k.sem("mg.pe"), n)
32	    src = b[:, 0:384].rearrange("p (m t) -> p m t", m=3)
33	    gain = s["gcol"][:, 14:17].unsqueeze(2)
34	    if c == 2:
35	        v.tensor_tensor(s["gT24"][:, :, 0:24], src[:, :, 104:128], gain.to_broadcast([128, 3, 24]), ALU.mult).then_inc(k.sem("mg.t"), 1)
36	    v.tensor_tensor(s["gT"][:, :, 128 * c : 128 * c + 128], src, gain.to_broadcast([128, 3, 128]), ALU.mult).then_inc(k.sem("mg.t"), 1)
~~~

Grep output was cut before the rest of src/unet/plan.py, so any SPARE tenants from src/unet, beside prow, pcol and rot of src/pythia/plan.py, and the waits for bank 5 before turn_rows were not shown and stay open. Does the changed kernel pass?

## Verdict

1. The change reorders mamba_layer, moves banks, adds vald3, f2, f3 and loosens waits.
2. vald3 starts at MA 16992 + 3072 = 20064, on dg blocks 12 to 14, read by taps 0. DVE writes it after ms.pe 2, behind those taps on PE. It does not meet rxs. f3 fits (arena lines 4 to 18).
3. ms.dv counts in DVE order: link 1-3, values 4-6, late_values 7-8, state_copy 9, late_values 10, carried 11, copy 12, carried 13. ms.pe runs link 1, turn 2-3, state 4, inside 5, carried 6, state 7, inside 8-9, carried 10. The constants match and no cycle was found.
4. The pwo and down(k, 1) load covers yT. Its PE reader at output.py:10 stands ahead of gate 0, and mj.pe 11 covers both.
5. The heaviest risk is partial_send without mg.r24: rb block 2 (MA 13824 to 16896) covers remote valT, putT and getT. mr.s 48 needs three deals, each likely counting every core, sent after mg.sq 3, behind inside 0 and carried_pe 1. Closed on that reading.
6. pb2 overlays r24, but copy 6 waits mr.pe 7, behind sum24 on PE. p24 overlays link and put2, behind state 1.
7. Fades wait md.dv 6, and ACT has waited md.dv 9 for nrl.
8. Open: SPARE tenants and bank 5 before turn_rows. Weighed as small.

Forecast: passes.

## The check

~~~text
tile_stack_unet_mamba780_pythia1b.py: 39 modules, 1895 lines
Relative error of output 0 in the simulator: 2.766e-03
Relative error of output 1 in the simulator: 4.553e-03
Relative error of output 2 in the simulator: 5.439e-03
1 passed
~~~

## What the pass rests on

The run passed with relative errors up to 5.439e-03, so no hazard fired. The wait on mr.s 48 in partial_send is the one cross-core order that the change substitutes for mg.r24 64. Does the check fail once that wait alone is removed?

The mr.s 48 wait holds Pool until every core has likely sent its squares, which follow mg.sq 3 and so its carried_pe 1. partial_send 0 writes rb block 2 at MA 13824 to 16896 on other cores, over getT. Without the wait, copied(k, 2) still follows sum24's mg.r24 64, but that message leaves after partial24, which stands ahead of carried_pe 1 on PE. The remote read of getT and this write then have no order, which the race detector should report.

~~~diff
--- a/src/mamba/rows.py
+++ b/src/mamba/rows.py
@@ -50,7 +50,6 @@
     eng.wait_ge(k.sem("mr.pe"), x + 1)
     (eng.copy if WHO[x] == "a" else eng.tensor_copy)(dst, bank[:]).then_inc(copied(k, x)[0], 1)
 def partial_send(k, j):
-    k.pool.wait_ge(k.sem("mr.s"), 48)
     for x in range(3 * j, 3 * j + 3):
         k.pool.wait_ge(*copied(k, x))
     src = k.sb["pb"][:, j] if j < 2 else k.sb["pb2"][:]
~~~

The likely result is a data race: RaceCondition between the partial_send 0 write into rb on another core and a PE matmul of carried_pe 1 that reads getT there.

~~~text
tile_stack_unet_mamba780_pythia1b.py: 39 modules, 1894 lines
E   concourse.bass_interp.WorkerRaceCondition: Worker process crashed during simulation: 1 (exit code 1), 2 (exit code 1), 3 (exit code 1), 4 (exit code 1), 5 (exit code 1), 6 (exit code 1), 7 (exit code 1), 8 (exit code 1)
E   Worker 1 raised bass_rust.RaceCondition: Multi-core race on timed_kernel/rb_166: prior op issued by core 0, current op issued by core 6 (detected on core 0)
E   WRITE(timed_kernel/rb_166) without proper synchronization with prior op READ(timed_kernel/getT_186) which is core 0 PE instruction #1104, but this WRITE is only synchronized with core 0 PE instructions through #1103.
E   Prior Instruction I-2455 :  PE Matmult wait:S[ms_dv]>=12 out=[dt.float32@bank0_set:[[512, 128], [1, 384]]] in=[dt.bfloat16@timed_kernel/S1_170_set:[[384, 128], [1, 384]], dt.bfloat16@timed_kernel/getT_186_set+128:[[384, 128], [1, 128]]] start_tensor_calc=True stop_tensor_calc=True tile_size=(128, 128) tile_position=(0, 0)  update:S[ms_pe]++1 layer=timed_kernel
E   Current Instruction I-2651 :  PL RemoteDMABroadcastHostgenTriggerAnt wait:S[mr_ea]>=1 out=[dt.bfloat16@timed_kernel/rb_166_set+3072:[[4608, 128], [1, 1536]]] in=[dt.bfloat16@timed_kernel/pb_161_set:[[3072, 128], [1, 1536]]] contiguous_bytes=3072 remote_sem=209 remote_sem_name=mr_r0 local_sem_update=SyncUpdate(sync_type='semaphore', id=210, ant_name='mr_l', update_mode='sem-add-imm', update_value=16, update_reg=None) src_stride_d=4194304 src_stride_i=262144 src_stride_j=0 dst_stride_s=4194304 dst_stride_i=262144 dst_stride_j=0 dim_i=16 dim_j=1 dst_shared=False cce=0 cce_dtype=0 replica_group_size=8 port_peer_only=False  layer=timed_kernel
E   Prior READ AP: PhysicalAccessPattern(ap=[[384, 128], [1, 128]], offset=128, dtype=dt.bfloat16, dynamic_ap_info=None, memref='timed_kernel/getT_186', memsetref='timed_kernel/getT_186_set', shape_register=None, bass_ap=None)
E   Current WRITE AP: PhysicalAccessPattern(ap=[[4608, 16], [1, 1536]], offset=445440, dtype=dt.bfloat16, dynamic_ap_info=None, memref='timed_kernel/rb_166', memsetref='timed_kernel/rb_166_set', shape_register=None, bass_ap=None)
E   Shadow view of prior READ:1570
E   Shadow view of current WRITE:1980
E   Prior Instruction Traceback:
E     File "test_sim_stack_unet_mamba780_pythia1b.py", line 1161, in test_tile_stack_unet_mamba780_pythia1b
E       _rtest()
E     File "test_sim_stack_unet_mamba780_pythia1b.py", line 867, in test_tile_stack_unet_mamba780_pythia1b
E       _ret = tile_stack_unet_mamba780_pythia1b_kernel(tc, ins, outs)
E     File "src/main.py:9, in tile_stack_unet_mamba780_pythia1b_kernel
E       schedule__run(common_kernel__Kernel(tc, ins, outs))
E     File "src/schedule.py:229, in schedule__run
E       schedule__mamba_layer(k, y0)
E     File "src/schedule.py:127, in schedule__mamba_layer
E       mamba_ssd__carried_pe(k, 1, b[0])
E     File "src/mamba/ssd.py:76, in mamba_ssd__carried_pe
E       k.pe.matmul(bank[:, 0:mamba_config__MINE], k.sb["getT"][:, 128 * c : 128 * c + 128], k.sb[f"S{c}"][:]).then_inc(k.sem("ms.pe"), 1)
E   Current Instruction Traceback:
E     File "test_sim_stack_unet_mamba780_pythia1b.py", line 1161, in test_tile_stack_unet_mamba780_pythia1b
E       _rtest()
E     File "test_sim_stack_unet_mamba780_pythia1b.py", line 867, in test_tile_stack_unet_mamba780_pythia1b
E       _ret = tile_stack_unet_mamba780_pythia1b_kernel(tc, ins, outs)
E     File "src/main.py:9, in tile_stack_unet_mamba780_pythia1b_kernel
E       schedule__run(common_kernel__Kernel(tc, ins, outs))
E     File "src/schedule.py:230, in schedule__run
E       schedule__pythia_layer(k, y1)
E     File "src/schedule.py:161, in schedule__pythia_layer
E       mamba_rows__partial_send(k, 0)
E     File "src/mamba/rows.py:56, in mamba_rows__partial_send
E       common_exchange__deal(k, k.sb["rb"][:, mamba_rows__BLOCKS[j]], src, "R (S a) c -> S (R a) c", k.sem(f"mr.r{j}"), k.sem("mr.l"))
E     File "src/common/exchange.py:7, in common_exchange__deal
E       return k.pool.remote_dma_broadcast_einops(dst, src, remote_sem=arrived, local_sem=local, rearrange=pattern)
E     File "concourse/bass.py", line 830, in remote_dma_broadcast_einops
E   (The other workers' errors are in this exception's `raised`, and on stderr.)
1 failed
~~~

## Why

In src/mamba/rows.py, partial_send 0 writes block 2 of rb on every core, over bytes of getT. The changed schedule issues partial24 on PE ahead of carried_pe 1, which reads getT, so mg.r24 64 no longer stands behind that read. Pool's wait on mr.s 48 does: squares_send follows mg.sq 3, which follows gate 1 and carried_dve 1, hence carried_pe 1. With that wait alone removed, the run raised RaceCondition between core 6's write of rb and core 0's getT matmul. The runs do not isolate the other reordered banks, counts and tiles; the pass covers them only together.

The partial sends into rb held where Pool waited for messages that the cores send after their last getT read, and raced where the messages already received could leave before it.

Read before the verdict: src/mamba/plan.py:1-60, src/common/arena.py:1-60, src/schedule.py:1-80, src/mamba/output.py:1-75, src/mamba/rows.py:1-80, src/mamba/decay.py:1-65, src/schedule.py:146-225, src/mamba/gate.py:1-60.
